# Will this change to a Trainium2 kernel pass its check?

The kernel runs 3 model parts in a row (beit, qwen317, starcoder3) on the 8 cores of one Trainium2 chip. It is written with Tile and Bass and kept as a source tree under src/, which a build step joins into one file. The check builds it, runs it in the instruction-level simulator with the race detector on, and compares the outputs with a reference. The source before the change passes.

## The change

~~~diff
--- a/src/beit/attn.py
+++ b/src/beit/attn.py
@@ -43,19 +43,19 @@
     return k.bank(2 * (u % DEPTH), 2)
 def dve(k):
     nc, s = k.nc.vector, k.sem
-    for u in range(UNITS + 1):
-        if u < UNITS:
-            nc.wait_ge(s["a_s"], u + 1)
-            nc.tensor_reduce(k.sb("b_nmax")[:, u : u + 1], banks(k, u)[:, 0:640], axis=FREE, op=MAX, negate=True).then_inc(s["a_max"], 1)
-        if u >= 1:
-            n = u - 1
-            nc.wait_ge(s["a_exp"], n + 1)
-            nc.reciprocal(k.sb("b_rec")[:, n : n + 1], k.sb("b_sum")[:, n : n + 1]).then_inc(s["a_rec"], 1)
-            if n % 4 != 3:
-                nc.wait_ge(s["a_pt"], n + 1)
-                if n >= 2:
-                    nc.wait_ge(s["a_av"], n - 1)
-                nc.tensor_copy(k.sb("b_pT")[:, n % 2, :], k.bank_bf(6)[:, 0:640]).then_inc(s["a_pd"], 1)
+    for u in range(-2, UNITS):
+        if u + 2 < UNITS:
+            n = u + 2
+            nc.wait_ge(s["a_s"], n + 1)
+            nc.tensor_reduce(k.sb("b_nmax")[:, n : n + 1], banks(k, n)[:, 0:640], axis=FREE, op=MAX, negate=True).then_inc(s["a_max"], 1)
+        if u >= 0:
+            nc.wait_ge(s["a_exp"], u + 1)
+            nc.reciprocal(k.sb("b_rec")[:, u : u + 1], k.sb("b_sum")[:, u : u + 1]).then_inc(s["a_rec"], 1)
+            if u % 4 != 3:
+                nc.wait_ge(s["a_pt"], u + 1)
+                if u >= 2:
+                    nc.wait_ge(s["a_av"], u - 1)
+                nc.tensor_copy(k.sb("b_pT")[:, u % 2, :], k.bank_bf(6)[:, 0:640]).then_inc(s["a_pd"], 1)
 def act(k):
     nc, s = k.nc.scalar, k.sem
     for u in range(UNITS + 2):
--- a/src/beit/ln1.py
+++ b/src/beit/ln1.py
@@ -22,9 +22,9 @@
             nc.tensor_scalar(h[:, n, :], x[:, n, :], mv[:, n, 0:1], rs[:, n : n + 1], SUB, MUL).then_inc(s["l_hn"], 1)
         if i == 0:
             fold.first_dve(k)
-        if i == 1:
+        if i == 3:
             fold.bias_dve(k)
-        if i == 2:
+        if i == 4:
             fold.value_dve(k)
         if i == TILES + 3:
             consts.vecs_dve(k, 1)
--- a/src/beit/load.py
+++ b/src/beit/load.py
@@ -2,16 +2,20 @@
 from src.beit.config import ORDER, SLOT, TILES
 from src.common.consts import VECS, column
 from src.common.kit import ADD, MUL
-WQKV, BV, SMALL, TOEP, WO, WUP, WDOWN, END = 2, 8, 9, 16, 17, 19, 20, 21
-X = (0, 1, 5, 6, 7)
+WQKV, BV, SMALL, TOEP, WO, WUP, WDOWN, END = 1, 8, 9, 16, 17, 19, 20, 21
+X = (0, 4, 5, 6, 7)
 SEMS = ("b_pre", "b_ga")
-def loads(k, pid):
+def first_loads(k):
     x, wq = k.ins["beit_x"], k.sb("b_wqkv")
     tiles = [(k.sb("b_x")[:, i, :], x[i * 128 : (i + 1) * 128, :], None) for i in range(TILES)]
     weights = [(wq[:, n, :, :], by_eight(k.ins[f"beit_w_{name}"][:, :]), None) for n, name in enumerate(("q", "k", "v"))]
-    out = tiles[:2] + weights + tiles[2:]
+    out = tiles[:1] + weights + tiles[1:]
     out.append((k.sb("b_bv")[:], k.ins["beit_b_v"][:].partition_broadcast(128), None))
-    out += [(k.sb(name)[:], k.ins[src][:].partition_broadcast(80), None) for name, src in (("b_bo", "beit_b_o"), ("b_lsa", "beit_ls_a"))]
+    assert len(out) == SMALL
+    return out
+def loads(k, pid):
+    x = k.ins["beit_x"]
+    out = [(k.sb(name)[:], k.ins[src][:].partition_broadcast(80), None) for name, src in (("b_bo", "beit_b_o"), ("b_lsa", "beit_ls_a"))]
     for i in ORDER:
         a = SLOT[i]
         out.append((k.sb("b_xown")[a * 16 : (a + 1) * 16, :], x[bass.ds(pid * 16 + i * 128, 16), :], None))
@@ -21,7 +25,7 @@
     out += [(k.sb("b_wo")[:, j : j + 4, :], wo[:, j : j + 4, :], None) for j in (0, 4)]
     out.append((k.sb("b_wup")[:], rows(k, "beit_w_up"), None))
     out.append((k.sb("b_wdown")[:], rows(k, "beit_w_down"), (("l_qe", 3 * TILES), ("l_ve", TILES))))
-    assert len(out) == END
+    assert len(out) == END - SMALL
     return out
 def by_eight(w):
     return w.rearrange("(p j) c -> p j c", j=8)
--- a/src/beit/mlp.py
+++ b/src/beit/mlp.py
@@ -1,7 +1,7 @@
 from src.beit import load
 from src.beit.config import FT, MT, TILES
 from src.beit.oproj import PIECE, RESIDUAL
-from src.common import exchange, stream
+from src.common import clock, exchange, stream
 from src.common.consts import column
 from src.common.kit import ACT
 SEMS = ("u_m", "u_g", "d_o", "d_ed", "d_ea", "d_sent")
@@ -10,6 +10,7 @@
 PAIR = (0, 2, 4, 6, 2)
 def up_pe(k):
     nc, s, h2T = k.nc.tensor, k.sem, k.sb("b_h2T_all")
+    clock.spin(k, 3, 10)
     stream.landed(k, nc, load.WUP)
     for p in range(FT // PIECE):
         nc.wait_ge(s[f"h_in{p}"], exchange.LANDED)
--- a/src/beit/oproj.py
+++ b/src/beit/oproj.py
@@ -1,32 +1,36 @@
 from src.beit import load
 from src.beit.config import FT, OWN, TILES
-from src.common import exchange, stream
+from src.common import clock, exchange, stream
 from src.common.consts import column
 from src.common.counts import ROOT_LN2, STAT_LN2
 from src.common.kit import ACT, ADD, MUL, SUB
 SEMS = ("o_p", "o_d", "o_a", "o_xb", "h_sent")
-RESIDUAL = 13
+RESIDUAL = 19
+QUARTERS, QUARTER = 4, 256
 REMOTE = ("h_in0", "h_in1", "h_in2", "h_in3")
 HALF = FT // 2
 PIECE = 2
 def pe(k):
     nc, s, ident, mixo, h2 = k.nc.tensor, k.sem, k.sb("ident"), k.sb("b_mixo"), k.sb("b_h2")
+    clock.spin(k, 5, 10)
     nc.wait_ge(s["a_in"], exchange.LANDED * TILES)
     turn(nc, (k.bank_bf(0), k.bank_bf(1)), mixo, ident, s["o_p"])
     nc.wait_ge(s["o_d"], 1)
     nc.wait_ge(s["o_a"], 1)
-    for n in range(2):
+    for n in range(QUARTERS):
         for j in range(FT):
             if n == 0 and j % HALF == 0:
                 stream.landed(k, nc, load.WO + j // HALF)
-            mm = nc.matmul(k.bank(2 + n)[0:OWN, :], k.sb("b_mixT")[:, j, :], k.sb("b_wo")[:, j, n * 512 : (n + 1) * 512], start=j == 0, stop=j == FT - 1)
+            mm = nc.matmul(quarter(k, n), k.sb("b_mixT")[:, j, :], k.sb("b_wo")[:, j, n * QUARTER : (n + 1) * QUARTER], start=j == 0, stop=j == FT - 1)
         mm.then_inc(s["o_p"], 1)
-    turn(nc, (k.bank_bf(4), k.bank_bf(5)), h2, ident, s["o_p"], ((s["o_d"], 9), (s["o_a"], 2)))
-    nc.wait_ge(s["o_d"], 6)
+    turn(nc, (k.bank_bf(4), k.bank_bf(5)), h2, ident, s["o_p"], ((s["o_d"], 15), (s["o_a"], 2)))
+    nc.wait_ge(s["o_d"], 12)
     for j in range(FT):
         t = nc.transpose(k.bank(6 + j // HALF)[:, j % HALF * OWN : (j % HALF + 1) * OWN], k.sb("b_x1")[:, j * 128 : (j + 1) * 128], k.sb("ident32")[0:OWN, 0:OWN])
         if j % HALF == HALF - 1:
             t.then_inc(s["o_p"], 1)
+def quarter(k, n):
+    return k.bank(n)[0:OWN, 0:QUARTER]
 def residual_pool(k):
     nc, s, xb = k.nc.gpsimd, k.sem["o_xb"], k.sb("b_xb")
     nc.wait_ge(k.sem["l_ve"], TILES)
@@ -48,26 +52,26 @@
     nc.wait_ge(s["o_p"], 1)
     nc.tensor_copy(k.sb("b_mixT")[:, 0:HALF, :], k.bank_bf(0)[:, 0 : HALF * OWN].rearrange("p (j t) -> p j t", t=OWN)).then_inc(s["o_d"], 1)
     nc.wait_ge(s["o_xb"], 2)
-    for n in range(2):
-        at = slice(n * 512, (n + 1) * 512)
+    for n in range(QUARTERS):
+        at = slice(n * QUARTER, (n + 1) * QUARTER)
         nc.wait_ge(s["o_p"], 3 + n)
-        nc.tensor_tensor(x1[:, at], k.bank(2 + n)[0:OWN, :], k.sb("b_lsa")[:, at], MUL).then_inc(s["o_d"], 1)
+        nc.tensor_tensor(x1[:, at], quarter(k, n), k.sb("b_lsa")[:, at], MUL).then_inc(s["o_d"], 1)
         nc.wait_ge(s["o_d"], 3 * n + 2)
         nc.tensor_tensor(x1[:, at], x1[:, at], xb[:, at], ADD).then_inc(s["o_d"], 1)
         nc.wait_ge(s["o_d"], 3 * n + 3)
-        nc.bn_stats(out=bn[:, 0, n, :], in_=x1[:, at]).then_inc(s["o_d"], 1)
-    nc.wait_ge(s["o_d"], 7)
-    nc.bn_aggr(out=mv[:, 0, :], in_=bn[:, 0, :, :]).then_inc(s["stat"], 1)
+        nc.bn_stats(out=bn[:, n // 2, n % 2, :], in_=x1[:, at]).then_inc(s["o_d"], 1)
+    nc.wait_ge(s["o_d"], 13)
+    nc.bn_aggr(out=mv[:, 0, :], in_=bn[:, 0:2, :, :].rearrange("p a b c -> p (a b) c")).then_inc(s["stat"], 1)
     nc.wait_ge(s["root"], ROOT_LN2 + 1)
     nc.reciprocal(rs[:, 0:1], rs[:, 0:1]).then_inc(s["flip"], 1)
     nc.wait_ge(s["flip"], ROOT_LN2 + 1)
     nc.scalar_tensor_tensor(rs[:, 1:2], mv[:, 0, 0:1], -1.0, rs[:, 0:1], MUL, MUL).then_inc(s["o_d"], 1)
     nc.tensor_scalar(k.sb("b_h2")[:, 0:512], x1[:, 0:512], mv[:, 0, 0:1], rs[:, 0:1], SUB, MUL).then_inc(s["o_d"], 1)
-    nc.wait_ge(s["o_p"], 5)
+    nc.wait_ge(s["o_p"], 7)
     for j in range(HALF):
         nc.tensor_scalar(k.sb("b_h2T")[:, j, :], k.bank_bf(4)[:, j * OWN : (j + 1) * OWN], column(k, "beit_g_m", j), column(k, "beit_b_m", j), MUL, ADD).then_inc(s["o_d"], 1)
     for h in range(2):
-        nc.wait_ge(s["o_p"], 7 + h)
+        nc.wait_ge(s["o_p"], 9 + h)
         src = k.bank(6 + h)[:, 0 : HALF * OWN].rearrange("p (j a q) -> p a j q", j=HALF, q=16)
         out = k.sb("b_xbT")[:, :, h * HALF : (h + 1) * HALF, :]
         for a in range(TILES):
@@ -79,16 +83,16 @@
     nc.activation(k.sb("b_mixT")[:, HALF:FT, :], k.bank_bf(1)[:, 0 : HALF * OWN].rearrange("p (j t) -> p j t", t=OWN), ACT.Copy).then_inc(s["o_a"], 1)
     nc.wait_ge(s["stat"], STAT_LN2 + 1)
     nc.activation(k.sb("b_rs")[0:OWN, 0:1], k.sb("b_mv")[0:OWN, 0, 1:2], ACT.Sqrt, bias=k.sb("eps6")[0:OWN]).then_inc(s["root"], 1)
-    nc.wait_ge(s["o_d"], 8)
+    nc.wait_ge(s["o_d"], 14)
     nc.activation(k.sb("b_h2")[:, 512:1024], k.sb("b_x1")[:, 512:1024], ACT.Identity, bias=k.sb("b_rs")[0:OWN, 1:2], scale=k.sb("b_rs")[0:OWN, 0:1]).then_inc(s["o_a"], 1)
-    nc.wait_ge(s["o_p"], 6)
+    nc.wait_ge(s["o_p"], 8)
     for j in range(HALF):
         nc.activation(k.sb("b_h2T")[:, HALF + j, :], k.bank_bf(5)[:, j * OWN : (j + 1) * OWN], ACT.Identity,
                       bias=column(k, "beit_b_m", HALF + j), scale=column(k, "beit_g_m", HALF + j)).then_inc(s["o_a"], 1)
 def pool(k):
     for p in range(FT // PIECE):
         on_act = p * PIECE // HALF
-        k.nc.gpsimd.wait_ge(k.sem["o_a" if on_act else "o_d"], (p + 1) * PIECE - HALF + 2 if on_act else 9 + (p + 1) * PIECE)
+        k.nc.gpsimd.wait_ge(k.sem["o_a" if on_act else "o_d"], (p + 1) * PIECE - HALF + 2 if on_act else 15 + (p + 1) * PIECE)
         at = slice(p * PIECE, (p + 1) * PIECE)
         exchange.spread(k, k.sb("b_h2T_all")[:, :, at, :], k.sb("b_h2T")[:, at, :], "R p j t -> S p R j t", f"h_in{p}", "h_sent")
 
--- a/src/main.py
+++ b/src/main.py
@@ -43,13 +43,12 @@
         for part in (rows, b_plan.plan(), q_plan.plan(), s_plan.plan()):
             plan.place(part)
         k = Kit(tc, ins, outs, plan)
-        pid = nc.partition_id()
         k.y0_all = nc.dram_tensor("y0_all", [640, 1024], BF)
         k.y1_all = nc.dram_tensor("y1_all", [256, 2048], BF)
         k.y2_all = nc.dram_tensor("y2_all", [256, 3072], BF)
         k.sem = sems.take(tc, LOCAL, REMOTE)
         with tc.tile_critical(name="layers"):
-            schedule.sp(k, pid)
+            schedule.sp(k)
             schedule.pe(k)
             schedule.act(k)
             schedule.dve(k)
--- a/src/qwen/load.py
+++ b/src/qwen/load.py
@@ -8,7 +8,7 @@
 SEMS = ("q_small_in",)
 def loads(k):
     mixed, normed, handed = (("a_in", 80),), (("h_in3", 16),), (("y_in1", 16),)
-    gate_up = (mixed, normed, normed, normed, handed, handed)
+    gate_up = (mixed, mixed, normed, normed, handed, handed)
     out = []
     for name, lo, n in (("q", 0, 256), ("k", 256, 128), ("v", 384, 128)):
         out.append((k.sb("q_wqkv")[:, :, lo : lo + n], rows(k, f"qwen317_w_{name}"), None))
--- a/src/schedule.py
+++ b/src/schedule.py
@@ -218,12 +218,11 @@
     s_mlp.rows_pool(k, 0)
     mlp.down_pool(k, S, 1)
     s_mlp.rows_pool(k, 1)
-def sp(k, pid):
-    beit = b_load.loads(k, pid)
-    stream.issue(k, beit[: b_load.SMALL], 0)
+def sp(k):
+    stream.issue(k, b_load.first_loads(k), 0)
     consts.loads(k, k.nc.sync, 1)
     consts.loads(k, k.nc.sync, 2)
-    stream.issue(k, beit[b_load.SMALL :], b_load.SMALL)
+    stream.issue(k, b_load.loads(k, k.nc.sync.partition_id()), b_load.SMALL)
     q_load.small_sp(k)
     stream.issue(k, q_load.loads(k) + s_load.loads(k), b_load.END)
 
~~~

## Review

The change touches attn.py, ln1.py, load.py, mlp.py, oproj.py, main.py, qwen/load.py and schedule.py. How do the tensor, vector and scalar engines of src/beit/attn.py wait for one another, and how deep is the bank rotation?

~~~text
$ cat -n src/beit/attn.py | sed -n '1,80p'
1	from src.beit import load
2	from src.beit.config import ORDER, TILES
3	from src.common import clock, exchange, stream
4	from src.common.kit import ACT, FREE, MAX
5	UNITS, DEPTH = 2 * TILES, 3
6	SEMS = ("a_s", "a_max", "a_exp", "a_rec", "a_pt", "a_pd", "a_pa", "a_av", "a_mix", "a_sent")
7	REMOTE = ("a_in",)
8	def emptied(s, u):
9	    return (s["a_pa"], (u + 1) // 4) if u % 4 == 3 else (s["a_pd"], u + 1 - (u + 1) // 4)
10	def pe(k):
11	    nc, s, p, pT, v = k.nc.tensor, k.sem, k.sb("b_p"), k.sb("b_pT"), k.sb("b_v")
12	    clock.spin(k, 3, 6)
13	    nc.wait_ge(s["l_z"], 2)
14	    nc.wait_ge(s["l_qe"], 3 * TILES)
15	    nc.wait_ge(s["l_ve"], TILES)
16	    stream.landed(k, nc, load.TOEP)
17	    for u in range(DEPTH):
18	        scores(k, u)
19	    for u in range(UNITS):
20	        nc.wait_ge(s["a_exp"], u + 1)
21	        if u:
22	            nc.wait_ge(*emptied(s, u - 1))
23	        for c in range(TILES):
24	            tr = nc.transpose(k.bank_bf(6)[:, c * 128 : (c + 1) * 128], p[:, u % DEPTH, c * 128 : (c + 1) * 128], k.sb("ident")[:])
25	        tr.then_inc(s["a_pt"], 1)
26	        if u + DEPTH < UNITS:
27	            scores(k, u + DEPTH)
28	        nc.wait_ge(*emptied(s, u))
29	        if u:
30	            nc.wait_ge(s["a_mix"], u)
31	        head = u % 2 * 64
32	        for c in range(TILES):
33	            mm = nc.matmul(k.bank(7)[:, 0:64], pT[:, u % 2, c * 128 : (c + 1) * 128], v[:, c, head : head + 64], start=c == 0, stop=c == TILES - 1)
34	        mm.then_inc(s["a_av"], 1)
35	def scores(k, u):
36	    nc, i, head = k.nc.tensor, ORDER[u // 2], u % 2
37	    ps, u0 = banks(k, u), 512 - 128 * i
38	    for lo, hi in ((0, 512), (512, 640)):
39	        nc.matmul(ps[:, lo:hi], k.sb("flip")[:], k.sb("b_toep")[:, head, u0 + lo : u0 + hi], start=True, stop=False)
40	        mm = nc.matmul(ps[:, lo:hi], k.sb("b_qT")[:, head, i * 128 : (i + 1) * 128], k.sb("b_kT")[:, lo:hi], start=False, stop=True)
41	    mm.then_inc(k.sem["a_s"], 1)
42	def banks(k, u):
43	    return k.bank(2 * (u % DEPTH), 2)
44	def dve(k):
45	    nc, s = k.nc.vector, k.sem
46	    for u in range(UNITS + 1):
47	        if u < UNITS:
48	            nc.wait_ge(s["a_s"], u + 1)
49	            nc.tensor_reduce(k.sb("b_nmax")[:, u : u + 1], banks(k, u)[:, 0:640], axis=FREE, op=MAX, negate=True).then_inc(s["a_max"], 1)
50	        if u >= 1:
51	            n = u - 1
52	            nc.wait_ge(s["a_exp"], n + 1)
53	            nc.reciprocal(k.sb("b_rec")[:, n : n + 1], k.sb("b_sum")[:, n : n + 1]).then_inc(s["a_rec"], 1)
54	            if n % 4 != 3:
55	                nc.wait_ge(s["a_pt"], n + 1)
56	                if n >= 2:
57	                    nc.wait_ge(s["a_av"], n - 1)
58	                nc.tensor_copy(k.sb("b_pT")[:, n % 2, :], k.bank_bf(6)[:, 0:640]).then_inc(s["a_pd"], 1)
59	def act(k):
60	    nc, s = k.nc.scalar, k.sem
61	    for u in range(UNITS + 2):
62	        if u < UNITS:
63	            nc.wait_ge(s["a_max"], u + 1)
64	            if u >= DEPTH:
65	                nc.wait_ge(s["a_pt"], u - DEPTH + 1)
66	            nc.activation(k.sb("b_p")[:, u % DEPTH, :], banks(k, u)[:, 0:640], ACT.Exp, bias=k.sb("b_nmax")[:, u : u + 1],
67	                          accum_out=k.sb("b_sum")[:, u : u + 1]).then_inc(s["a_exp"], 1)
68	        if 1 <= u <= UNITS and u % 4 == 0:
69	            n = u - 1
70	            nc.wait_ge(s["a_pt"], n + 1)
71	            nc.wait_ge(s["a_av"], n - 1)
72	            nc.activation(k.sb("b_pT")[:, 1, :], k.bank_bf(6)[:, 0:640], ACT.Copy).then_inc(s["a_pa"], 1)
73	        if u >= 2:
74	            n = u - 2
75	            nc.wait_ge(s["a_av"], n + 1)
76	            nc.wait_ge(s["a_rec"], n + 1)
77	            nc.activation(k.sb("b_mix")[:, n // 2, n % 2 * 64 : n % 2 * 64 + 64], k.bank(7)[:, 0:64], ACT.Copy,
78	                          scale=k.sb("b_rec")[:, n : n + 1]).then_inc(s["a_mix"], 1)
79	def pool(k):
80	    for a in range(TILES):
~~~

DEPTH is 3, scores(u + 3) follows transpose u on the tensor engine (lines 24 to 27), and the vector engine's pT copy of unit n waits a_av at n - 1 from unit 2 on (lines 56 and 57). From unit 3 on, the new maximum two units ahead then waits scores that line 27 issues before line 28; those of units 0 to 2 come from line 18. How does src/beit/oproj.py use banks and counters before the change?

~~~text
$ cat -n src/beit/oproj.py | sed -n '1,80p'
1	from src.beit import load
2	from src.beit.config import FT, OWN, TILES
3	from src.common import exchange, stream
4	from src.common.consts import column
5	from src.common.counts import ROOT_LN2, STAT_LN2
6	from src.common.kit import ACT, ADD, MUL, SUB
7	SEMS = ("o_p", "o_d", "o_a", "o_xb", "h_sent")
8	RESIDUAL = 13
9	REMOTE = ("h_in0", "h_in1", "h_in2", "h_in3")
10	HALF = FT // 2
11	PIECE = 2
12	def pe(k):
13	    nc, s, ident, mixo, h2 = k.nc.tensor, k.sem, k.sb("ident"), k.sb("b_mixo"), k.sb("b_h2")
14	    nc.wait_ge(s["a_in"], exchange.LANDED * TILES)
15	    turn(nc, (k.bank_bf(0), k.bank_bf(1)), mixo, ident, s["o_p"])
16	    nc.wait_ge(s["o_d"], 1)
17	    nc.wait_ge(s["o_a"], 1)
18	    for n in range(2):
19	        for j in range(FT):
20	            if n == 0 and j % HALF == 0:
21	                stream.landed(k, nc, load.WO + j // HALF)
22	            mm = nc.matmul(k.bank(2 + n)[0:OWN, :], k.sb("b_mixT")[:, j, :], k.sb("b_wo")[:, j, n * 512 : (n + 1) * 512], start=j == 0, stop=j == FT - 1)
23	        mm.then_inc(s["o_p"], 1)
24	    turn(nc, (k.bank_bf(4), k.bank_bf(5)), h2, ident, s["o_p"], ((s["o_d"], 9), (s["o_a"], 2)))
25	    nc.wait_ge(s["o_d"], 6)
26	    for j in range(FT):
27	        t = nc.transpose(k.bank(6 + j // HALF)[:, j % HALF * OWN : (j % HALF + 1) * OWN], k.sb("b_x1")[:, j * 128 : (j + 1) * 128], k.sb("ident32")[0:OWN, 0:OWN])
28	        if j % HALF == HALF - 1:
29	            t.then_inc(s["o_p"], 1)
30	def residual_pool(k):
31	    nc, s, xb = k.nc.gpsimd, k.sem["o_xb"], k.sb("b_xb")
32	    nc.wait_ge(k.sem["l_ve"], TILES)
33	    for n in range(7):
34	        stream.landed(k, nc, load.SMALL + n)
35	    nc.tensor_tensor(xb[:], k.sb("b_bo")[:], k.sb("b_lsa")[:], MUL).then_inc(s, 1)
36	    nc.wait_ge(s, 1)
37	    nc.tensor_tensor(xb[:], xb[:], k.sb("b_xown")[:], ADD).then_inc(s, 1)
38	def turn(nc, banks, src, ident, done, ready=None):
39	    for j in range(FT):
40	        if ready and j % HALF == 0:
41	            nc.wait_ge(*ready[j // HALF])
42	        t = nc.transpose(banks[j // HALF][:, j % HALF * OWN : (j % HALF + 1) * OWN], src[:, j * 128 : (j + 1) * 128], ident[0:OWN, 0:OWN])
43	        if j % HALF == HALF - 1:
44	            t.then_inc(done, 1)
45	def dve(k):
46	    nc, s, x1, xb = k.nc.vector, k.sem, k.sb("b_x1"), k.sb("b_xb")
47	    bn, mv, rs = k.sb("b_bn")[0:OWN], k.sb("b_mv")[0:OWN], k.sb("b_rs")[0:OWN]
48	    nc.wait_ge(s["o_p"], 1)
49	    nc.tensor_copy(k.sb("b_mixT")[:, 0:HALF, :], k.bank_bf(0)[:, 0 : HALF * OWN].rearrange("p (j t) -> p j t", t=OWN)).then_inc(s["o_d"], 1)
50	    nc.wait_ge(s["o_xb"], 2)
51	    for n in range(2):
52	        at = slice(n * 512, (n + 1) * 512)
53	        nc.wait_ge(s["o_p"], 3 + n)
54	        nc.tensor_tensor(x1[:, at], k.bank(2 + n)[0:OWN, :], k.sb("b_lsa")[:, at], MUL).then_inc(s["o_d"], 1)
55	        nc.wait_ge(s["o_d"], 3 * n + 2)
56	        nc.tensor_tensor(x1[:, at], x1[:, at], xb[:, at], ADD).then_inc(s["o_d"], 1)
57	        nc.wait_ge(s["o_d"], 3 * n + 3)
58	        nc.bn_stats(out=bn[:, 0, n, :], in_=x1[:, at]).then_inc(s["o_d"], 1)
59	    nc.wait_ge(s["o_d"], 7)
60	    nc.bn_aggr(out=mv[:, 0, :], in_=bn[:, 0, :, :]).then_inc(s["stat"], 1)
61	    nc.wait_ge(s["root"], ROOT_LN2 + 1)
62	    nc.reciprocal(rs[:, 0:1], rs[:, 0:1]).then_inc(s["flip"], 1)
63	    nc.wait_ge(s["flip"], ROOT_LN2 + 1)
64	    nc.scalar_tensor_tensor(rs[:, 1:2], mv[:, 0, 0:1], -1.0, rs[:, 0:1], MUL, MUL).then_inc(s["o_d"], 1)
65	    nc.tensor_scalar(k.sb("b_h2")[:, 0:512], x1[:, 0:512], mv[:, 0, 0:1], rs[:, 0:1], SUB, MUL).then_inc(s["o_d"], 1)
66	    nc.wait_ge(s["o_p"], 5)
67	    for j in range(HALF):
68	        nc.tensor_scalar(k.sb("b_h2T")[:, j, :], k.bank_bf(4)[:, j * OWN : (j + 1) * OWN], column(k, "beit_g_m", j), column(k, "beit_b_m", j), MUL, ADD).then_inc(s["o_d"], 1)
69	    for h in range(2):
70	        nc.wait_ge(s["o_p"], 7 + h)
71	        src = k.bank(6 + h)[:, 0 : HALF * OWN].rearrange("p (j a q) -> p a j q", j=HALF, q=16)
72	        out = k.sb("b_xbT")[:, :, h * HALF : (h + 1) * HALF, :]
73	        for a in range(TILES):
74	            bias = k.sb("b_bdl")[:, h * HALF : (h + 1) * HALF].unsqueeze(2).to_broadcast([128, HALF, 16])
75	            nc.tensor_tensor(out[:, a, :, :], src[:, a, :, :], bias, ADD).then_inc(s["o_d"], 1)
76	def act(k):
77	    nc, s = k.nc.scalar, k.sem
78	    nc.wait_ge(s["o_p"], 2)
79	    nc.activation(k.sb("b_mixT")[:, HALF:FT, :], k.bank_bf(1)[:, 0 : HALF * OWN].rearrange("p (j t) -> p j t", t=OWN), ACT.Copy).then_inc(s["o_a"], 1)
80	    nc.wait_ge(s["stat"], STAT_LN2 + 1)
~~~

The change also sets the second gate_up guard to mixed instead of normed. Which tiles does src/qwen/load.py load under these guards, and in what order?

~~~text
$ cat -n src/qwen/load.py | sed -n '1,39p'
1	from src.beit.load import END as BEIT_END, rows
2	from src.common.kit import MUL
3	WQKV = BEIT_END
4	WO = WQKV + 3
5	WGU = WO + 1
6	WDOWN = WGU + 6
7	END = WDOWN + 6
8	SEMS = ("q_small_in",)
9	def loads(k):
10	    mixed, normed, handed = (("a_in", 80),), (("h_in3", 16),), (("y_in1", 16),)
11	    gate_up = (mixed, normed, normed, normed, handed, handed)
12	    out = []
13	    for name, lo, n in (("q", 0, 256), ("k", 256, 128), ("v", 384, 128)):
14	        out.append((k.sb("q_wqkv")[:, :, lo : lo + n], rows(k, f"qwen317_w_{name}"), None))
15	    out.append((k.sb("q_wo")[:], rows(k, "qwen317_w_o"), mixed))
16	    for c in range(3):
17	        for n, name in enumerate(("gate", "up")):
18	            out.append((k.sb("q_wgu")[:, c, n, :, :], rows(k, f"qwen317_w_{name}")[:, :, c * 256 : (c + 1) * 256], gate_up[2 * c + n]))
19	    down = rows(k, "qwen317_w_down")
20	    out += [(k.sb("q_wdown")[:, m, :], down[:, m, :], handed) for m in range(6)]
21	    assert len(out) == END - WQKV
22	    return out
23	def small_sp(k):
24	    s = k.sem["q_small_in"]
25	    for n, name in enumerate(("cos", "sin")):
26	        k.nc.sync.dma_start(out=k.sb("q_cs")[:, :, n, :], in_=k.ins[f"qwen317_{name}"][:, :].rearrange("(a p) c -> p a c", p=128)).then_inc(s, 16)
27	    for n, name in enumerate(("qn", "kn")):
28	        k.nc.sync.dma_start(out=k.sb("q_gn")[:, n, :], in_=k.ins[f"qwen317_g_{name}"][:].partition_broadcast(128)).then_inc(s, 16)
29	def tables_pool(k):
30	    nc, cs, gn, tab = k.nc.gpsimd, k.sb("q_cs"), k.sb("q_gn"), k.sb("q_tab")
31	    nc.wait_ge(k.sem["o_p"], 4)
32	    nc.wait_ge(k.sem["q_small_in"], 64)
33	    for t in range(4):
34	        half = slice(0, 64) if t in (0, 3) else slice(64, 128)
35	        for n, heads in enumerate((slice(0, 2), slice(2, 3))):
36	            shape = [128, 2, 2 - n, 64]
37	            c = cs[:, :, t % 2, :].unsqueeze(2).to_broadcast(shape)
38	            g = gn[:, n, half].unsqueeze(1).unsqueeze(1).to_broadcast(shape)
39	            nc.tensor_tensor(tab[:, :, t, heads, :], c, g, MUL).then_inc(k.sem["q_tab"], 1)
~~~

src/qwen/load.py shows the guard moved is that of the up weights of chunk 0 of q_wgu (lines 16 to 18), and tables_pool writes q_tab after o_p at 4 (line 31), which the changed projection reaches after the second of its four quarters. Hazards to weigh: q_wgu and q_tab against live BEiT tiles, quarter banks, o_d and o_p counts, load queue order, fold order, spins. Where does src/beit/plan.py place the BEiT tiles?

~~~text
$ cat -n src/beit/plan.py | sed -n '1,25p'
1	from src.common.arena import stack
2	from src.common.kit import BF, F32
3	from src.common.layout import ACTS, TAIL, W1
4	def plan():
5	    weights, _ = stack(W1, ("b_toep", (128, 2, 1152), BF), ("b_wqkv", (128, 3, 8, 128), BF), ("b_wo", (128, 8, 1024), BF),
6	                       ("b_wup", (128, 8, 512), BF), ("b_wdown", (128, 4, 1024), BF))
7	    folded, _ = stack(W1 + 35_328, ("b_wf", (128, 3, 8, 128), BF), ("b_bvb", (128, 128), F32), ("b_vrow", (1, 128), F32), ("b_one", (1, 128), F32),
8	                      ("b_kb", (128, 1), F32))
9	    weights2, _ = stack(ACTS + 40_960, ("b_p", (128, 3, 640), BF))
10	    packs, _ = stack(ACTS + 55_296, ("vec_rows0", (128, 128), BF), ("vec_rows1", (128, 128), BF), ("vec_rows2", (128, 128), BF))
11	    first, _ = stack(ACTS, ("b_x", (128, 5, 1024), BF), ("b_hT", (128, 8, 640), BF))
12	    attn, end = stack(ACTS + 20_480, ("b_qT", (128, 2, 640), BF), ("b_kT", (128, 640), BF), ("b_v", (128, 5, 128), BF),
13	                      ("b_pT", (128, 2, 640), BF), ("b_mix", (128, 5, 128), BF), ("b_gb", (128, 2, 8), BF), ("b_g32", (128, 8), F32))
14	    assert end <= ACTS + 30_720
15	    ring, _ = stack(ACTS + 30_720, ("b_h", (128, 5, 1024), BF))
16	    mlp, _ = stack(ACTS, ("b_h2T_all", (128, 8, 8, 80), BF), ("b_recv", (128, 5, 1024), BF), ("b_part", (128, 5, 1024), BF),
17	                   ("b_hidT", (128, 4, 640), BF), ("b_h2", (80, 1024), BF), ("b_h2T", (128, 8, 80), BF))
18	    keep, end = stack(ACTS + 40_960, ("b_x1", (80, 1024), F32), ("b_xb", (80, 1024), F32), ("b_bo", (80, 1024), BF),
19	                      ("b_lsa", (80, 1024), BF), ("b_mixo", (80, 1024), BF), ("b_mixT", (128, 8, 80), BF), ("b_bv", (128, 128), BF),
20	                      ("b_xown", (80, 1024), BF), ("b_bn", (128, 5, 2, 6), F32), ("b_mv", (128, 5, 2), F32), ("b_rs", (128, 5), F32),
21	                      ("b_nmax", (128, 10), F32), ("b_sum", (128, 10), F32), ("b_rec", (128, 10), F32), ("b_q8", (128, 1), F32),
22	                      ("b_bdl", (128, 8), F32), ("b_lsmT", (128, 8), F32), ("b_xbT", (128, 5, 8, 16), F32), ("b_y0T", (128, 5, 128), BF),
23	                      ("b_ytmp", (128, 2, 8, 16), F32), ("b_ysq", (128, 2, 128), BF), ("b_y0", (128, 5, 128), BF))
24	    assert end <= TAIL, end - ACTS
25	    return weights + weights2 + packs + folded + first + attn + ring + mlp + keep
~~~

Where does src/qwen/plan.py place q_wgu and q_tab, and after which other tiles?

~~~text
$ cat -n src/qwen/plan.py | sed -n '1,24p'
1	from src.common import mlp
2	from src.common.arena import stack
3	from src.common.kit import BF, F32
4	from src.common.layout import ACTS, TAIL, W1, W2
5	def plan():
6	    weights, end = stack(W2, ("q_wqkv", (128, 16, 512), BF), ("q_wo", (128, 2, 2048), BF), ("q_wgu", (128, 3, 2, 16, 256), BF), ("q_wdown", (128, 6, 2048), BF))
7	    assert end == ACTS
8	    early, end = stack(TAIL, ("q_ss", (16, 2), F32), ("q_ss_all", (128, 2), F32), ("q_cs", (128, 2, 2, 64), BF), ("q_gn", (128, 2, 128), BF))
9	    attn, end = stack(W1, ("q_tab", (128, 2, 4, 3, 64), F32), ("q_un", (128, 2, 512), F32), ("q_rope", (128, 2, 4, 3, 64), F32), ("q_junk", (128, 3, 128), BF),
10	                      ("q_qk", (128, 2, 3, 128), BF), ("q_qkT", (128, 2, 3, 128), BF), ("q_v", (128, 2, 128), BF), ("q_p", (128, 2, 2, 256), BF),
11	                      ("q_pT", (128, 2, 4, 128), BF), ("q_mixT", (128, 2, 2, 128), BF), ("q_small", (128, 64), F32))
12	    assert end <= W1 + 27_136, end - W1
13	    handed, _ = stack(W1 + 27_136, ("b_hg", (128, 2, 256), BF))
14	    recv, end = stack(W1 + 35_328, ("q_recv_o", (128, 2, 2048), BF))
15	    assert end == W2
16	    recv2, _ = stack(W2, ("q_recv", (128, 2, 2048), BF))
17	    wide, _ = stack(ACTS, ("q_h_all", (128, 2, 8, 256), BF), ("q_h2_all", (128, 2, 8, 256), BF))
18	    turned = stack(ACTS + 8_192, ("q_hT0", (128, 16, 128), BF))[0] + stack(ACTS + 30_720, ("q_hT1", (128, 16, 128), BF))[0]
19	    part, _ = stack(ACTS + 30_720, ("q_part", (128, 2, 2048), BF))
20	    acts, end = stack(ACTS + 40_960, ("q_x1T", (128, 2, 256), F32), ("q_h2T", (128, 2, 256), BF), ("q_y1T", (128, 2, 256), BF), ("q_y1", (128, 2, 256), BF),
21	                      *mlp.ROWS, ("r_sq", (128, 2, 256), F32), ("r_g", (128, 2, 384), F32), ("r_tok", (128, 2, 64), F32), ("r_rs", (128, 2, 16), F32),
22	                      ("s_mom", (128, 2, 48), F32), ("s_h", (128, 2, 384), BF))
23	    assert end <= ACTS + 58_880, end - ACTS
24	    return weights + early + attn + handed + recv + recv2 + wide + turned + part + acts
~~~

By the stack sizes q_tab spans 0 to 6144 (2x4x3x64x4) from W1, while b_wo begins at 10752 (4608 + 6144), so q_tab meets b_toep and b_wqkv alone among the weights stack; q_wgu lies above W2, which line 15 of the Qwen plan puts at W1 + 43520 (35328 + 8192), the end of b_wdown. How does src/main.py place the four parts and use pid, which the change moves to the sync engine?

~~~text
$ cat -n src/main.py | sed -n '1,62p'
1	from concourse import mybir
2	from src import schedule
3	from src.beit import attn as b_attn
4	from src.beit import fold as b_fold
5	from src.beit import ln1 as b_ln1
6	from src.beit import load as b_load
7	from src.beit import mlp as b_mlp
8	from src.beit import oproj as b_oproj
9	from src.beit import plan as b_plan
10	from src.beit import tail as b_tail
11	from src.common import arena, consts, counts, exchange, mlp, sems, stream
12	from src.common.kit import BF, Kit
13	from src.common.layout import CONSTS, W1
14	from src.qwen import attn as q_attn
15	from src.qwen import load as q_load
16	from src.qwen import mlp as q_mlp
17	from src.qwen import oproj as q_oproj
18	from src.qwen import plan as q_plan
19	from src.qwen import qkv as q_qkv
20	from src.star import mlp as s_mlp
21	from src.star import norm as s_norm
22	from src.star import plan as s_plan
23	ALL = ("core_a", "core_b", "hbm")
24	def input_shard_spec():
25	    spec = {f"beit_w_{n}": (None, ALL) for n in ("q", "k", "v", "up")}
26	    spec |= {f"beit_b_{n}": (ALL,) for n in ("q", "k", "v", "up")}
27	    spec |= {"beit_pos_bias": (ALL, None), "beit_w_down": (ALL, None)}
28	    spec |= {f"qwen317_w_{n}": (None, ALL) for n in ("q", "k", "v", "gate", "up")}
29	    spec |= {f"qwen317_w_{n}": (ALL, None) for n in ("o", "down")}
30	    spec |= {"starcoder3_w_up": (None, ALL), "starcoder3_b_up": (ALL,), "starcoder3_w_down": (ALL, None)}
31	    return spec
32	LOCAL = [*stream.names(), *counts.SEMS, *consts.SEMS, *b_load.SEMS, *b_fold.SEMS, *b_ln1.SEMS, *b_attn.SEMS, *b_oproj.SEMS, *b_mlp.SEMS, *b_tail.SEMS, *q_load.SEMS, *q_qkv.SEMS, *q_attn.SEMS, *q_oproj.SEMS,
33	         *q_mlp.SEMS, *mlp.SEMS, *s_norm.SEMS, *s_mlp.SEMS]
34	REMOTE = [*b_attn.REMOTE, *b_oproj.REMOTE, *b_mlp.REMOTE, *b_tail.REMOTE, *q_oproj.REMOTE, *mlp.REMOTE, *s_norm.REMOTE, *s_mlp.REMOTE]
35	SENDS = {"a_sent": 5, "h_sent": 4, "d_sent": 5, "y_sent": 4, "p_sent": 6, "sent": 5 + 2 + 2 + 4 + 6}
36	def tile_stack_beit_qwen317_starcoder3_kernel(tc, ins, outs):
37	    nc = tc.nc
38	    base = -(-nc.sbuf_base // 32) * 32
39	    with nc.sbuf_tensor([128, arena.SIZE], mybir.dt.uint8) as slab:
40	        plan = arena.Arena(nc, slab, base, arena.psum_tensor(nc))
41	        rows, end = arena.stack(CONSTS, *consts.rows())
42	        assert end <= W1, end
43	        for part in (rows, b_plan.plan(), q_plan.plan(), s_plan.plan()):
44	            plan.place(part)
45	        k = Kit(tc, ins, outs, plan)
46	        pid = nc.partition_id()
47	        k.y0_all = nc.dram_tensor("y0_all", [640, 1024], BF)
48	        k.y1_all = nc.dram_tensor("y1_all", [256, 2048], BF)
49	        k.y2_all = nc.dram_tensor("y2_all", [256, 3072], BF)
50	        k.sem = sems.take(tc, LOCAL, REMOTE)
51	        with tc.tile_critical(name="layers"):
52	            schedule.sp(k, pid)
53	            schedule.pe(k)
54	            schedule.act(k)
55	            schedule.dve(k)
56	            schedule.pool(k)
57	            for name, n in (("y0_in0", 32), ("y0_in1", 48), ("y1_in", 64), ("y2_in", 96)):
58	                nc.gpsimd.wait_ge(k.sem[name], n)
59	            for name, n in SENDS.items():
60	                nc.gpsimd.wait_ge(k.sem[name], n * exchange.SENT)
61	        for out, src in zip(outs, (k.y0_all, k.y1_all, k.y2_all)):
62	            nc.sync.dma_start(out=out[:, :], in_=src[:, :])
~~~

What does the spin of src/common/clock.py do on the tensor engine, and which bank, tile or semaphore does it touch?

~~~text
$ grep -rnE . src/common/clock.py
1:def spin(k, bank, count):
2:    ident = k.sb("ident")[:]
3:    for _ in range(count):
4:        k.nc.tensor.matmul(k.bank(bank), ident, ident.unsqueeze(1).to_broadcast([128, 4, 128]), start=True, stop=True)
~~~

Spin writes a whole bank on the tensor engine without any semaphore. How does src/beit/ln1.py order its loop on each engine, and where do bias_dve and value_dve stand relative to what the other engines wait for?

~~~text
$ cat -n src/beit/ln1.py | sed -n '1,80p'
1	from src.beit import fold, load
2	from src.beit.config import FT, TILES
3	from src.common import clock, consts, stream
4	from src.common.counts import ROOT_LN1, STAT_LN1
5	from src.common.kit import ACT, ADD, MUL, SUB
6	SEMS = ("l_z", "l_st", "l_hn", "l_tr", "l_ev", "l_qk", "l_v", "l_qe", "l_ve")
7	def dve(k):
8	    nc, s = k.nc.vector, k.sem
9	    x, h, bn, mv, rs = k.sb("b_x"), k.sb("b_h"), k.sb("b_bn"), k.sb("b_mv"), k.sb("b_rs")
10	    for i in range(TILES + 4):
11	        if i < TILES:
12	            stream.landed(k, nc, load.X[i])
13	            for c in range(2):
14	                nc.bn_stats(out=bn[:, i, c, :], in_=x[:, i, c * 512 : (c + 1) * 512]).then_inc(s["l_st"], 1)
15	            nc.wait_ge(s["l_st"], 2 * i + 2)
16	            nc.bn_aggr(out=mv[:, i, :], in_=bn[:, i, :, :]).then_inc(s["stat"], 1)
17	        if 1 <= i <= TILES:
18	            n = i - 1
19	            nc.wait_ge(s["root"], ROOT_LN1 + n + 1)
20	            nc.reciprocal(rs[:, n : n + 1], rs[:, n : n + 1]).then_inc(s["flip"], 1)
21	            nc.wait_ge(s["flip"], ROOT_LN1 + n + 1)
22	            nc.tensor_scalar(h[:, n, :], x[:, n, :], mv[:, n, 0:1], rs[:, n : n + 1], SUB, MUL).then_inc(s["l_hn"], 1)
23	        if i == 0:
24	            fold.first_dve(k)
25	        if i == 1:
26	            fold.bias_dve(k)
27	        if i == 2:
28	            fold.value_dve(k)
29	        if i == TILES + 3:
30	            consts.vecs_dve(k, 1)
31	            consts.vecs_dve(k, 2)
32	        if i >= 4:
33	            n = i - 4
34	            nc.wait_ge(s["l_v"], n + 1)
35	            if n == 0:
36	                nc.wait_ge(s["w_d"], 5)
37	            nc.tensor_tensor(k.sb("b_v")[:, n, :], k.bank(6 + n % 2)[:, 0:128], k.sb("b_bvb")[:], ADD).then_inc(s["l_ve"], 1)
38	def zeros_dve(k):
39	    for head in range(2):
40	        other = slice(64 - head * 64, 128 - head * 64)
41	        k.nc.vector.memset(k.sb("b_qT")[other, head, :], 0.0).then_inc(k.sem["l_z"], 1)
42	def act(k):
43	    nc, s, hT = k.nc.scalar, k.sem, k.sb("b_hT")
44	    for i in range(TILES + 3):
45	        if i < TILES:
46	            nc.wait_ge(s["stat"], STAT_LN1 + i + 1)
47	            nc.activation(k.sb("b_rs")[:, i : i + 1], k.sb("b_mv")[:, i, 1:2], ACT.Sqrt, bias=k.sb("eps6")[:]).then_inc(s["root"], 1)
48	        if i == 1:
49	            fold.scale_act(k)
50	        if 2 <= i <= TILES + 1:
51	            n = i - 2
52	            nc.wait_ge(s["l_tr"], n + 1)
53	            nc.activation(hT[:, :, n * 128 : (n + 1) * 128], k.bank_bf(n % 2).rearrange("p (j t) -> p j t", j=FT), ACT.Copy).then_inc(s["l_ev"], 1)
54	        if i >= 3:
55	            n = i - 3
56	            ps, at = k.bank(4 + n % 2), slice(n * 128, (n + 1) * 128)
57	            nc.wait_ge(s["l_qk"], 2 * n + 2)
58	            if n == 0:
59	                nc.wait_ge(s["w_d"], 3)
60	            for head in range(2):
61	                own = slice(head * 64, head * 64 + 64)
62	                nc.activation(k.sb("b_qT")[own, head, at], ps[own, 0:128], ACT.Identity, bias=k.sb("b_q8")[own], scale=0.125).then_inc(s["l_qe"], 1)
63	            nc.activation(k.sb("b_kT")[:, at], ps[:, 128:256], ACT.Identity, bias=k.sb("b_kb")[:]).then_inc(s["l_qe"], 1)
64	def pe(k):
65	    nc, s, h, hT, w = k.nc.tensor, k.sem, k.sb("b_h"), k.sb("b_hT"), k.sb("b_wf")
66	    for i in range(TILES + 1):
67	        if i < TILES:
68	            nc.wait_ge(s["l_hn"], i + 1)
69	            if i >= 2:
70	                nc.wait_ge(s["l_ev"], i - 1)
71	            for j in range(FT):
72	                t = nc.transpose(k.bank_bf(i % 2)[:, j * 128 : (j + 1) * 128], h[:, i, j::FT], k.sb("ident")[:])
73	            t.then_inc(s["l_tr"], 1)
74	        if i == 0:
75	            fold.bias_pe(k)
76	            clock.spin(k, 7, 4)
77	        if i == TILES:
78	            nc.wait_ge(s["w_d"], 5)
79	            consts.pe(k, 1)
80	            consts.pe(k, 2)
~~~

What do bias_dve and value_dve of src/beit/fold.py wait for and signal, and which tensor engine step waits on them?

~~~text
$ cat -n src/beit/fold.py | sed -n '1,54p'
1	from src.beit import load
2	from src.beit.config import FT
3	from src.common import consts, stream
4	from src.common.consts import VECS, column
5	from src.common.kit import ACT, ADD, F32, MUL
6	SEMS = ("w_pool", "w_act", "w_b", "w_d")
7	ON_ACT = (1, 3, 5, 7)
8	def ready(k, engine, n=3):
9	    for m in range(n):
10	        stream.landed(k, engine, load.WQKV + m)
11	def scale_pool(k):
12	    nc, s = k.nc.gpsimd, k.sem
13	    nc.wait_ge(s["w_d"], 1)
14	    ready(k, nc)
15	    for j in range(FT):
16	        if j not in ON_ACT:
17	            nc.tensor_scalar(k.sb("b_wf")[:, :, j, :], k.sb("b_wqkv")[:, :, j, :], k.sb("b_g32")[:, j : j + 1], 0.0, MUL, ADD).then_inc(s["w_pool"], 1)
18	def scale_act(k):
19	    nc, s = k.nc.scalar, k.sem
20	    nc.wait_ge(s["w_d"], 1)
21	    ready(k, nc)
22	    for j in ON_ACT:
23	        nc.activation(k.sb("b_wf")[:, :, j, :], k.sb("b_wqkv")[:, :, j, :], ACT.Copy, scale=k.sb("b_g32")[:, j : j + 1]).then_inc(s["w_act"], 1)
24	def bias_pe(k):
25	    nc, s, w, b = k.nc.tensor, k.sem, k.sb("b_wqkv"), k.sb("b_gb")[:, 1, :]
26	    nc.wait_ge(s["w_d"], 1)
27	    ready(k, nc)
28	    for n in range(2):
29	        for j in range(FT):
30	            mm = nc.matmul(k.bank(3)[:, n : n + 1], w[:, n, j, :], b[:, j : j + 1], start=j == 0, stop=j == FT - 1)
31	    mm.then_inc(s["w_b"], 1)
32	    for j in range(FT):
33	        mm = nc.matmul(k.bank(3)[0:1, 128:256], b[:, j : j + 1], w[:, 2, j, :], start=j == 0, stop=j == FT - 1)
34	    mm.then_inc(s["w_b"], 1)
35	    nc.wait_ge(s["w_d"], 4)
36	    nc.matmul(k.bank(2)[:, 0:128], k.sb("b_one")[0:1, :], k.sb("b_vrow")[0:1, :], start=True, stop=True).then_inc(s["w_b"], 1)
37	def first_dve(k):
38	    nc, s = k.nc.vector, k.sem
39	    nc.wait_ge(s["b_ga"], 32)
40	    nc.memset(k.sb("b_one")[0:1, :], 1.0)
41	    nc.tensor_copy(k.sb("b_g32")[:], k.sb("b_gb")[:, 0, :]).then_inc(s["w_d"], 1)
42	def bias_dve(k):
43	    nc, s = k.nc.vector, k.sem
44	    nc.wait_ge(s["w_b"], 2)
45	    consts.vecs_dve(k, 0)
46	    nc.wait_ge(s["c_d"], VECS[0])
47	    nc.tensor_scalar(k.sb("b_q8")[:], k.bank(3)[:, 0:1], column(k, "beit_b_q", 0), 0.125, ADD, MUL).then_inc(s["w_d"], 1)
48	    nc.tensor_scalar(k.sb("b_kb")[:], k.bank(3)[:, 1:2], column(k, "beit_b_k", 0), 0.0, ADD, ADD).then_inc(s["w_d"], 1)
49	    nc.tensor_copy(k.sb("b_vrow")[0:1, :], k.bank(3)[0:1, 128:256]).then_inc(s["w_d"], 1)
50	def value_dve(k):
51	    nc, s = k.nc.vector, k.sem
52	    nc.wait_ge(s["w_b"], 3)
53	    stream.landed(k, nc, load.BV)
54	    nc.tensor_tensor(k.sb("b_bvb")[:], k.bank(2)[:, 0:128], k.sb("b_bv")[:], ADD).then_inc(s["w_d"], 1)
~~~

bias_pe waits w_d at 4, which bias_dve raises at loop step 3 in the change. bias_pe stands after transpose 0 (ln1 line 75). What does the rest of ln1.py's tensor engine loop do with banks 3, 6 and 7, and with w_d?

~~~text
$ cat -n src/beit/ln1.py | sed -n '78,97p'
78	            nc.wait_ge(s["w_d"], 5)
79	            consts.pe(k, 1)
80	            consts.pe(k, 2)
81	            clock.spin(k, 3, 4)
82	        if i >= 1:
83	            n = i - 1
84	            if n == 0:
85	                nc.wait_ge(s["w_pool"], FT - len(fold.ON_ACT))
86	                nc.wait_ge(s["w_act"], len(fold.ON_ACT))
87	            nc.wait_ge(s["l_ev"], n + 1)
88	            if n >= 2:
89	                nc.wait_ge(s["l_qe"], 3 * (n - 1))
90	                nc.wait_ge(s["l_ve"], n - 1)
91	            at = slice(n * 128, (n + 1) * 128)
92	            for m in range(3):
93	                for j in range(FT):
94	                    wj, hj = w[:, m, j, :], hT[:, j, at]
95	                    out = k.bank(6 + n % 2)[:, 0:128] if m == 2 else k.bank(4 + n % 2)[:, m * 128 : (m + 1) * 128]
96	                    mm = nc.matmul(out, hj if m == 2 else wj, wj if m == 2 else hj, start=j == 0, stop=j == FT - 1)
97	                mm.then_inc(s["l_v" if m == 2 else "l_qk"], 1)
~~~

l_v at 1 comes from PE step 1, which follows bias_pe and so w_d at 4 from DVE step 3; DVE waits for it at step 4, after bias_dve, so the later fold steps do not block. In src/beit/mlp.py, which banks do up_pe and down_pe write, who reads bank 3 there, and does the count RESIDUAL + 2 * TILES still match?

~~~text
$ cat -n src/beit/mlp.py | sed -n '1,61p'
1	from src.beit import load
2	from src.beit.config import FT, MT, TILES
3	from src.beit.oproj import PIECE, RESIDUAL
4	from src.common import exchange, stream
5	from src.common.consts import column
6	from src.common.kit import ACT
7	SEMS = ("u_m", "u_g", "d_o", "d_ed", "d_ea", "d_sent")
8	REMOTE = ("d_in0", "d_in1", "d_in2")
9	LOW = 3
10	PAIR = (0, 2, 4, 6, 2)
11	def up_pe(k):
12	    nc, s, h2T = k.nc.tensor, k.sem, k.sb("b_h2T_all")
13	    stream.landed(k, nc, load.WUP)
14	    for p in range(FT // PIECE):
15	        nc.wait_ge(s[f"h_in{p}"], exchange.LANDED)
16	        if p == 0:
17	            nc.wait_ge(s["o_d"], RESIDUAL + 2 * TILES)
18	            nc.wait_ge(s["o_a"], 2 + FT // 2)
19	        for m in range(MT):
20	            for j in range(p * PIECE, (p + 1) * PIECE):
21	                for n, (a0, a1) in enumerate(((0, LOW), (LOW, TILES))):
22	                    rhs = h2T[:, :, j, a0 * 16 : a1 * 16].rearrange("p r (a q) -> p a r q", q=16)
23	                    mm = nc.matmul(k.bank(2 * m + n)[:, 0 : (a1 - a0) * 128], k.sb("b_wup")[:, j, m * 128 : (m + 1) * 128], rhs, start=j == 0, stop=j == FT - 1)
24	            if p == FT // PIECE - 1:
25	                mm.then_inc(s["u_m"], 1)
26	def up_act(k):
27	    nc, s = k.nc.scalar, k.sem
28	    for m in range(MT):
29	        nc.wait_ge(s["u_m"], m + 1)
30	        for n, (a0, a1) in enumerate(((0, LOW), (LOW, TILES))):
31	            nc.activation(k.sb("b_hidT")[:, m, a0 * 128 : a1 * 128], k.bank(2 * m + n)[:, 0 : (a1 - a0) * 128], ACT.Gelu_apprx_tanh,
32	                          bias=column(k, "beit_b_up", m)).then_inc(s["u_g"], 1)
33	def down_pe(k, a):
34	    nc, s = k.nc.tensor, k.sem
35	    if a == 0:
36	        stream.landed(k, nc, load.WDOWN)
37	    if a == TILES - 1:
38	        nc.wait_ge(s["d_ed"], 2)
39	        nc.wait_ge(s["d_ea"], 2)
40	    for n in range(2):
41	        for m in range(MT):
42	            if a == 0 and n == 0:
43	                nc.wait_ge(s["u_g"], 2 * (m + 1))
44	            mm = nc.matmul(k.bank(PAIR[a] + n), k.sb("b_hidT")[:, m, a * 128 : (a + 1) * 128], k.sb("b_wdown")[:, m, n * 512 : (n + 1) * 512], start=m == 0, stop=m == MT - 1)
45	        mm.then_inc(s["d_o"], 1)
46	def down_dve(k, a):
47	    nc, s = k.nc.vector, k.sem
48	    if a == 0:
49	        nc.wait_ge(s["a_sent"], exchange.SENT * TILES)
50	    nc.wait_ge(s["d_o"], 2 * a + 1)
51	    nc.tensor_copy(k.sb("b_part")[:, a, 0:512], k.bank(PAIR[a])).then_inc(s["d_ed"], 1)
52	def down_act(k, a):
53	    nc, s = k.nc.scalar, k.sem
54	    if a == 0:
55	        nc.wait_ge(s["a_sent"], exchange.SENT * TILES)
56	    nc.wait_ge(s["d_o"], 2 * a + 2)
57	    nc.activation(k.sb("b_part")[:, a, 512:1024], k.bank(PAIR[a] + 1), ACT.Copy).then_inc(s["d_ea"], 1)
58	def down_pool(k, a):
59	    k.nc.gpsimd.wait_ge(k.sem["d_ed"], a + 1)
60	    k.nc.gpsimd.wait_ge(k.sem["d_ea"], a + 1)
61	    exchange.scatter(k, k.sb("b_recv")[:, a, :], k.sb("b_part")[:, a, :], "R (S q) f -> S (R q) f", f"d_in{min(a, 2)}", "d_sent")
~~~

o_d ends at 29, namely 13 + 2 + 4 + 10, which RESIDUAL 19 + 2 * 5 meets. Which lines of src/ read o_p, o_d or o_a by a wait, so that each count the change shifts can be matched?

~~~text
$ grep -rnE 'wait_ge\(.*("o_[pda]"|o_a" if)|"b_bn"|"b_mv"|"b_rs"|"b_wo"' src
src/qwen/load.py:31:    nc.wait_ge(k.sem["o_p"], 4)
src/beit/mlp.py:17:            nc.wait_ge(s["o_d"], RESIDUAL + 2 * TILES)
src/beit/mlp.py:18:            nc.wait_ge(s["o_a"], 2 + FT // 2)
src/beit/plan.py:5:    weights, _ = stack(W1, ("b_toep", (128, 2, 1152), BF), ("b_wqkv", (128, 3, 8, 128), BF), ("b_wo", (128, 8, 1024), BF),
src/beit/plan.py:20:                      ("b_xown", (80, 1024), BF), ("b_bn", (128, 5, 2, 6), F32), ("b_mv", (128, 5, 2), F32), ("b_rs", (128, 5), F32),
src/beit/load.py:21:    out += [(k.sb("b_wo")[:, j : j + 4, :], wo[:, j : j + 4, :], None) for j in (0, 4)]
src/beit/ln1.py:9:    x, h, bn, mv, rs = k.sb("b_x"), k.sb("b_h"), k.sb("b_bn"), k.sb("b_mv"), k.sb("b_rs")
src/beit/ln1.py:47:            nc.activation(k.sb("b_rs")[:, i : i + 1], k.sb("b_mv")[:, i, 1:2], ACT.Sqrt, bias=k.sb("eps6")[:]).then_inc(s["root"], 1)
src/beit/oproj.py:16:    nc.wait_ge(s["o_d"], 1)
src/beit/oproj.py:17:    nc.wait_ge(s["o_a"], 1)
src/beit/oproj.py:22:            mm = nc.matmul(k.bank(2 + n)[0:OWN, :], k.sb("b_mixT")[:, j, :], k.sb("b_wo")[:, j, n * 512 : (n + 1) * 512], start=j == 0, stop=j == FT - 1)
src/beit/oproj.py:25:    nc.wait_ge(s["o_d"], 6)
src/beit/oproj.py:47:    bn, mv, rs = k.sb("b_bn")[0:OWN], k.sb("b_mv")[0:OWN], k.sb("b_rs")[0:OWN]
src/beit/oproj.py:48:    nc.wait_ge(s["o_p"], 1)
src/beit/oproj.py:53:        nc.wait_ge(s["o_p"], 3 + n)
src/beit/oproj.py:55:        nc.wait_ge(s["o_d"], 3 * n + 2)
src/beit/oproj.py:57:        nc.wait_ge(s["o_d"], 3 * n + 3)
src/beit/oproj.py:59:    nc.wait_ge(s["o_d"], 7)
src/beit/oproj.py:66:    nc.wait_ge(s["o_p"], 5)
src/beit/oproj.py:70:        nc.wait_ge(s["o_p"], 7 + h)
src/beit/oproj.py:78:    nc.wait_ge(s["o_p"], 2)
src/beit/oproj.py:81:    nc.activation(k.sb("b_rs")[0:OWN, 0:1], k.sb("b_mv")[0:OWN, 0, 1:2], ACT.Sqrt, bias=k.sb("eps6")[0:OWN]).then_inc(s["root"], 1)
src/beit/oproj.py:82:    nc.wait_ge(s["o_d"], 8)
src/beit/oproj.py:83:    nc.activation(k.sb("b_h2")[:, 512:1024], k.sb("b_x1")[:, 512:1024], ACT.Identity, bias=k.sb("b_rs")[0:OWN, 1:2], scale=k.sb("b_rs")[0:OWN, 0:1]).then_inc(s["o_a"], 1)
src/beit/oproj.py:84:    nc.wait_ge(s["o_p"], 6)
src/beit/oproj.py:91:        k.nc.gpsimd.wait_ge(k.sem["o_a" if on_act else "o_d"], (p + 1) * PIECE - HALF + 2 if on_act else 9 + (p + 1) * PIECE)
~~~

Whether the sync engine's partition_id may be taken inside a critical section was not shown, so that stays open. Does the changed kernel pass the check?

## Verdict

1. Attention: DVE takes maximum u + 2 before copy u. From u = 1 on, attn.py lines 20 to 28 issue those scores at PE step u - 1, before its wait on emptied(u - 1); lines 17 and 18 issue the first three. ACT's exp of unit u needs that unit's maximum, which DVE takes two steps earlier; its other waits in that step are on earlier units. No cycle; pT keeps its a_av wait.
2. Fold: PE stops in bias_pe for w_d 4, now raised at DVE step 3. That step needs root 3, which ACT raises before waiting l_tr. Step 4 needs l_v 1, from PE step 1. Banks 3 and 7 are rewritten only after w_d 4 or 5.
3. Quarters: banks 0 and 1 wait o_d 1 and o_a 1. The spin in bank 5 follows a_exp 10; the one in bank 3 follows o_d 15, after every quarter read.
4. Counts: o_d is 13, 15, 19, then 29 = 19 + 10; o_p is 2, 6, 8, 10. The waits match.
5. tables_pool keeps o_p 4, but q_tab ends at W1 + 6144 and b_wo starts at W1 + 10752.
6. q_wgu lies above W2 = W1 + 43520, beyond the BEiT weights, below ACTS; the lost h_in3 wait guarded no bytes there.
7. Loads: X[1] is slot 4, weights 1 to 3, matching the new indices.
8. Weighing most: sync partition_id inside the critical section. The sync loads alone use pid; its lowering there was not read, so it is open, likely harmless.

Forecast: passes.

## The check

~~~text
tile_stack_beit_qwen317_starcoder3.py: 34 modules, 1582 lines
Relative error of output 0 in the simulator: 3.366e-03
Relative error of output 1 in the simulator: 4.791e-03
Relative error of output 2 in the simulator: 5.373e-03
1 passed
~~~

## What the pass rests on

The check passed, so the forecast held, though the lowering of partition_id was not read. Among the choices of the change, the four quarter banks carry the projection: pe in src/beit/oproj.py issues all four quarters without a wait on the vector engine between them. Does the race detector object when two banks serve the four quarters?

quarter(k, n) in src/beit/oproj.py gives each projection quarter a bank of its own. The tensor engine issues four quarters one after another and first waits for the vector engine's later counts in the second turn, at o_d 15. The vector engine reads quarter n after o_p 3 + n. With bank n % 2, the matmul of quarter 2 overwrites bank 0 with no wait that orders it after the vector engine's product with b_lsa reads quarter 0; the same holds for quarter 3 in bank 1.

~~~diff
--- a/src/beit/oproj.py
+++ b/src/beit/oproj.py
@@ -30,7 +30,7 @@
         if j % HALF == HALF - 1:
             t.then_inc(s["o_p"], 1)
 def quarter(k, n):
-    return k.bank(n)[0:OWN, 0:QUARTER]
+    return k.bank(n % 2)[0:OWN, 0:QUARTER]
 def residual_pool(k):
     nc, s, xb = k.nc.gpsimd, k.sem["o_xb"], k.sb("b_xb")
     nc.wait_ge(k.sem["l_ve"], TILES)
~~~

Data race: the run likely stops with RaceCondition on PSUM bank 0, between the tensor engine's matmul of quarter 2 and the vector engine's tensor_tensor read of quarter 0.

~~~text
tile_stack_beit_qwen317_starcoder3.py: 34 modules, 1582 lines
E   concourse.bass_interp.WorkerRaceCondition: Worker process crashed during simulation: 3 (exit code 1), 5 (exit code 1), 6 (exit code 1), 7 (exit code 1), 8 (exit code 1)
E   Worker 3 raised bass_rust.PsumBankConflict: PSUM bank conflict (core 2): PE WRITE(psum_all) and the earlier DVE READ(psum_all) both use PSUM bank 0, partitions 0-31, and nothing orders them: the earlier instruction is DVE instruction #82 and engine PE is only synchronized with DVE instructions through #81. Two engines may not access one 2048-byte PSUM bank within the same 32-partition quadrant at the same time, reads included and whether or not their bytes overlap (here partitions 0-79 on DVE and 0-79 on PE): the bank is one single-ported RAM per partition and the hardware does not arbitrate. On trn2 the NEFF runs to completion and NRT reports TRAINIUM_NC_ERROR_TYPE_PSUM_COLLISION (NRT_EXEC_COMPLETED_WITH_ERR, code 1004), a colliding read can return corrupted data and a colliding Activation or DVE write is mostly dropped; measured for every pairing of a PE write, an Activation read or write and a DVE read or write in one block, clean across quadrants and across banks. Order the two with a semaphore wait, or put them on different banks. (neuron-cc's scheduler fences such pairs, in
E   Prior Instruction I-2613 : DVE TensorTensor wait:S[o_p]>=3 out=[dt.float32@timed_kernel/b_x1_140_set:[[1024, 80], [1, 256]]] in=[dt.float32@psum_all_set:[[4096, 80], [1, 256]], dt.bfloat16@timed_kernel/b_lsa_143_set:[[1024, 80], [1, 256]]] op=AluOpType.mult  update:S[o_d]++1 layer=timed_kernel
E   Current Instruction I-822 :  PE Matmult out=[dt.float32@psum_all_set:[[4096, 80], [1, 256]]] in=[dt.bfloat16@timed_kernel/b_wo_112_set+512:[[8192, 128], [1, 256]], dt.bfloat16@timed_kernel/b_mixT_145_set:[[640, 128], [1, 80]]] start_tensor_calc=True stop_tensor_calc=False tile_size=(128, 128) tile_position=(0, 0)  layer=timed_kernel
E   Prior READ AP: PhysicalAccessPattern(ap=[[4096, 80], [1, 256]], offset=0, dtype=dt.float32, dynamic_ap_info=None, memref='psum_all', memsetref='psum_all_set', shape_register=None, bass_ap=None)
E   Current WRITE AP: PhysicalAccessPattern(ap=[[4096, 80], [1, 256]], offset=0, dtype=dt.float32, dynamic_ap_info=None, memref='psum_all', memsetref='psum_all_set', shape_register=None, bass_ap=None)
E   Prior Instruction Traceback:
E     File "test_sim_stack_beit_qwen317_starcoder3.py", line 1161, in test_tile_stack_beit_qwen317_starcoder3
E       _rtest()
E     File "test_sim_stack_beit_qwen317_starcoder3.py", line 867, in test_tile_stack_beit_qwen317_starcoder3
E       _ret = tile_stack_beit_qwen317_starcoder3_kernel(tc, ins, outs)
E     File "src/main.py:54, in tile_stack_beit_qwen317_starcoder3_kernel
E       schedule__dve(k)
E     File "src/schedule.py:141, in schedule__dve
E       beit_oproj__dve(k)
E     File "src/beit/oproj.py:58, in beit_oproj__dve
E       nc.tensor_tensor(x1[:, at], beit_oproj__quarter(k, n), k.sb("b_lsa")[:, at], common_kit__MUL).then_inc(s["o_d"], 1)
E   Current Instruction Traceback:
E     File "test_sim_stack_beit_qwen317_starcoder3.py", line 1161, in test_tile_stack_beit_qwen317_starcoder3
E       _rtest()
E     File "test_sim_stack_beit_qwen317_starcoder3.py", line 867, in test_tile_stack_beit_qwen317_starcoder3
E       _ret = tile_stack_beit_qwen317_starcoder3_kernel(tc, ins, outs)
E     File "src/main.py:52, in tile_stack_beit_qwen317_starcoder3_kernel
E       schedule__pe(k)
E     File "src/schedule.py:25, in schedule__pe
E       beit_oproj__pe(k)
E     File "src/beit/oproj.py:24, in beit_oproj__pe
E       mm = nc.matmul(beit_oproj__quarter(k, n), k.sb("b_mixT")[:, j, :], k.sb("b_wo")[:, j, n * beit_oproj__QUARTER : (n + 1) * beit_oproj__QUARTER], start=j == 0, stop=j == beit_config__FT - 1)
E   (The other workers' errors are in this exception's `raised`, and on stderr.)
1 failed
~~~

## Why

In src/beit/oproj.py the changed pe issues four projection quarters with no wait on the vector engine between them, and quarter n writes bank n. The vector engine reads quarter n after o_p reaches 3 + n. With bank n % 2 instead, the run stopped: the matmul of quarter 2 and the tensor_tensor read of quarter 0 shared bank 0, and nothing ordered them. The runs do not isolate the attention, fold, load-order, partition_id, spin or guard changes.

The verdict held; the try named the right pair, but its forecast said RaceCondition, whereas worker 3 raised PsumBankConflict.

In these runs, projection pieces issued back to back held where each had a bank of its own, and failed where a later piece reused a bank with an unordered earlier read.

Read before the verdict: src/beit/attn.py:1-80, src/beit/oproj.py:1-80, src/qwen/load.py:1-39, src/beit/plan.py:1-25, src/qwen/plan.py:1-24, src/main.py:1-62, src/beit/ln1.py:1-80, src/beit/fold.py:1-54, src/beit/ln1.py:78-97, src/beit/mlp.py:1-61.
